# Will this change to a Trainium2 kernel pass its check?

The kernel runs 3 model parts in a row (qwen306, citri, f5) on the 8 cores of one Trainium2 chip. It is written with Tile and Bass and kept as a source tree under src/, which a build step joins into one file. The check builds it, runs it in the instruction-level simulator with the race detector on, and compares the outputs with a reference. The source before the change passes.

## The change

~~~diff
--- a/src/citri/conv.py
+++ b/src/citri/conv.py
@@ -31,10 +31,12 @@
     nc.scalar.copy(c[:, 3:], banks[1])
     return c, gained(ctx, 0, c, width)
 def gained(ctx, b, c, width):
-    out = ctx.sb(f"ln_cg{b}", [P, KD, width], BF16, plan.CG)
-    gain = ctx.kept[f"citri{b}"]["g_a_bf"].unsqueeze(2).to_broadcast([P, KD, width])
+    nc, w = ctx.nc, ctx.kept[f"citri{b}"]
+    out = ctx.sb(f"ln_cg{b}", [P, KD, width + 1], BF16, plan.CG)
+    nc.vector.tensor_copy(out[:, :, width:], w["b_a_bf"].unsqueeze(2))
+    gain = w["g_a_bf"].unsqueeze(2).to_broadcast([P, KD, width])
     for sl in (slice(0, 3), slice(3, KD)):
-        ctx.nc.vector.tensor_tensor(out[:, sl], c[:, sl], gain[:, sl], ALU.mult)
+        nc.vector.tensor_tensor(out[:, sl, :width], c[:, sl], gain[:, sl], ALU.mult)
     return out
 def centre(ctx, name, u, width, behind, repeats=()):
     nc, tiles = ctx.nc, [*range(KD), *repeats]
--- a/src/citri/ffn.py
+++ b/src/citri/ffn.py
@@ -1,4 +1,4 @@
-from src.citri import plan, taps
+from src.citri import plan
 from src.citri.config import FT, KD
 from src.common.base import F32, P
 from src.common.ffn import Ffn
@@ -8,22 +8,20 @@
 def run(ctx, b, c, cg, width):
     up, down = ([ctx.stream.take(f"{n}{b}_{j}") for j in range(3)] for n in ("cup", "cdown"))
     out = [ctx.bank(f"c_down{b}_{half}", [P, 3, width], F32, 4 + half) for half in range(2)]
-    matmuls, sums, used = taps.biases(ctx, b)
+    w = ctx.kept[f"citri{b}"]
     Ffn(
         ctx,
         f"citri_ffn{b}",
         c,
-        [cg[:, k, :] for k in range(KD)],
+        cg,
         lambda m, k: up[k // 2][:, k % 2, P * m : P * m + P],
         lambda m, n: down[m // 4][:, m % 4, P * n : P * n + P],
-        ctx.kept[f"citri{b}"]["up_bias"],
+        w["b_up"],
         FT,
-        (),
         dict(hid=plan.HID, sq=plan.SQ, rstd=plan.RSTD + 352, up=plan.UP),
         dict(up=0, var=6),
         [(out[0], range(3)), (out[1], range(3, KD))],
-        [*up, *down, *used, cg, ctx.kept["ones"], ctx.kept["eps"]],
-        (matmuls, sums),
+        [*up, *down, w["cols"].cols, ctx.kept["ones"], ctx.kept["eps"]],
     ).run()
     for n in ("cup", "cdown"):
         for j in range(3):
--- a/src/citri/squeeze.py
+++ b/src/citri/squeeze.py
@@ -14,7 +14,13 @@
         nc.tensor.matmul(ps, pool_bf[:, k : k + 1], w["w_sq"][:, k, :], start=k == 0, stop=k == KD - 1)
     mine = ctx.arena.const(f"sq_mine{b}", [1, SQ], F32)
     nc.vector.tensor_scalar(mine, ps, 1 / T, None, ALU.mult)
-    return ctx.broadcasts.gather(f"squeezed{b}", mine, "R p f -> S (R p) f")
+    every = ctx.broadcasts.gather(f"squeezed{b}", mine, "R p f -> S (R p) f")
+    ps = ctx.bank(f"sq_bias_sum{b}", [SQ, 1], F32, 7)
+    for k in range(KD):
+        nc.tensor.matmul(ps, w["w_sq"][:, k, :], w["b_down_bf"][:, k : k + 1], start=k == 0, stop=k == KD - 1)
+    w["sq_bias"] = ctx.arena.const(f"sq_bias{b}", [SQ, 1], F32)
+    nc.vector.tensor_tensor(w["sq_bias"], ps, w["b_sq_in"], ALU.add)
+    return every
 def gate(ctx, b, every):
     nc, w = ctx.nc, ctx.kept[f"citri{b}"]
     total = ctx.bank(f"sq_total{b}", [SQ, 1], F32, 7)
--- a/src/citri/taps.py
+++ b/src/citri/taps.py
@@ -1,5 +1,5 @@
 from src.citri import plan
-from src.citri.config import FT, KD, SQ, TAPS
+from src.citri.config import KD, SQ, TAPS
 from src.common.base import ACT, ALU, BF16, F32, P
 from src.common.vectors import Columns
 NAMES = ("taps", "g_a", "b_a", "b_up", "b_down", "ls")
@@ -32,22 +32,4 @@
     if i == 0:
         w["diag"] = ctx.sb(f"taps_diag{b}", [P, TAPS * KD, P], BF16, plan.DIAG + 7680 * b)
     ctx.nc.scalar.activation(w["diag"][:, i, :], ctx.kept["ident"], ACT.Copy, scale=w["taps"][:, i : i + 1])
-def biases(ctx, b):
-    nc, const, w = ctx.nc, ctx.arena.const, ctx.kept[f"citri{b}"]
-    up = [ctx.stream.take(f"cup{b}_{j}") for j in range(3)]
-    ps = ctx.bank(f"c_bias{b}", [P, FT + 1], F32, 7)
-    w["up_bias"], w["sq_bias"] = const(f"up_bias{b}", [P, FT], F32), const(f"sq_bias{b}", [SQ, 1], F32)
-    def matmuls():
-        for m in range(FT):
-            for k in range(KD):
-                lhs = up[k // 2][:, k % 2, P * m : P * m + P]
-                nc.tensor.matmul(ps[:, m : m + 1], lhs, w["b_a_bf"][:, k : k + 1], start=k == 0, stop=k == KD - 1)
-        for k in range(KD):
-            mm = nc.tensor.matmul(ps[:SQ, FT:], w["w_sq"][:, k, :], w["b_down_bf"][:, k : k + 1], start=k == 0, stop=k == KD - 1)
-        return mm
-    def sums():
-        nc.vector.tensor_tensor(w["up_bias"], ps[:, :FT], w["b_up"], ALU.add)
-        return nc.vector.tensor_tensor(w["sq_bias"], ps[:SQ, FT:], w["b_sq_in"], ALU.add)
-    tiles = [ps, w["up_bias"], w["sq_bias"], w["b_a_bf"], w["b_down_bf"], w["w_sq"], w["cols"].cols, w["b_sq_in"]]
-    return matmuls, sums, tiles
 
--- a/src/common/ffn.py
+++ b/src/common/ffn.py
@@ -2,34 +2,34 @@
 from src.common.base import ACT, ALU, BF16, F32, P
 LAG, BANKS = 3, 4
 class Ffn:
-    def __init__(self, ctx, name, c, x, up, down, bias, tiles, twice, at, banks, out, uses, late=None):
+    def __init__(self, ctx, name, c, x, up, down, bias, tiles, at, banks, out, uses):
         self.ctx, self.name, self.c, self.x, self.up, self.down, self.bias, self.tiles = ctx, name, c, x, up, down, bias, tiles
-        self.late = late
-        self.norm_tiles, self.out = [*range(c.shape[1]), *twice], out
-        self.width = w = c.shape[2]
+        self.n, self.width, self.out = c.shape[1], c.shape[2], out
+        w = self.width
         self.hid = ctx.sb(f"{name}_hid", [P, tiles, w], BF16, at["hid"])
         self.sq = ctx.sb(f"{name}_sq", list(c.shape), BF16, at["sq"])
         self.rstd = ctx.sb(f"{name}_rstd", [P, w], F32, at["rstd"])
+        self.sum = ctx.arena.const(f"{name}_bias", [P, tiles], F32)
         self.temps = [ctx.sb(f"{name}_up_n{i}", [P, w], F32, at["up"] + -(-4 * w // 32) * 32 * i) for i in range(BANKS)]
-        self.banks = [ctx.bank(f"{name}_up{i}", [P, w], F32, banks["up"] + i) for i in range(BANKS)]
+        self.banks = [ctx.bank(f"{name}_up{i}", [P, w + 1], F32, banks["up"] + i) for i in range(BANKS)]
         self.var = ctx.bank(f"{name}_var", [P, w], F32, banks["var"])
-        self.uses = [*uses, c, self.hid, self.sq, self.rstd, self.var, *self.temps, *self.banks, *(t for t, _ in out)]
+        self.uses = [*uses, c, x, self.hid, self.sq, self.rstd, self.sum, self.var, *self.temps, *self.banks, *(t for t, _ in out)]
         sem = ctx.tc.alloc_semaphore
         if "ffn_sems" not in ctx.kept:
-            ctx.kept["ffn_sems"] = [sem(f"ffn_{n}") for n in ("chain", "projected", "scaled", "activated", "finished", "late")]
-        self.chain, self.projected, self.scaled, self.activated, self.finished, self.lates = ctx.kept["ffn_sems"]
+            ctx.kept["ffn_sems"] = [sem(f"ffn_{n}") for n in ("chain", "projected", "scaled", "activated", "finished")]
+        self.chain, self.projected, self.scaled, self.activated, self.finished = ctx.kept["ffn_sems"]
     def project(self, m):
         pe = self.ctx.nc.tensor
         if m >= BANKS:
             pe.wait_ge(self.scaled, m - BANKS + 1)
-        for k, x in enumerate(self.x):
-            mm = pe.matmul(self.banks[m % BANKS], self.up(m, k), x, start=k == 0, stop=k == len(self.x) - 1)
+        for k in range(self.n):
+            mm = pe.matmul(self.banks[m % BANKS], self.up(m, k), self.x[:, k, :], start=k == 0, stop=k == self.n - 1)
         mm.then_inc(self.projected, 1)
     def variance(self):
-        pe, ones, last = self.ctx.nc.tensor, self.ctx.kept["ones"], len(self.norm_tiles) - 1
+        pe, ones = self.ctx.nc.tensor, self.ctx.kept["ones"]
         pe.wait_ge(self.chain, 1)
-        for i, k in enumerate(self.norm_tiles):
-            mm = pe.matmul(self.var, ones, self.sq[:, k, :], start=i == 0, stop=i == last)
+        for k in range(self.n):
+            mm = pe.matmul(self.var, ones, self.sq[:, k, :], start=k == 0, stop=k == self.n - 1)
         mm.then_inc(self.chain, 1)
     def accumulate(self, m):
         pe = self.ctx.nc.tensor
@@ -45,45 +45,39 @@
         act.use(self.ctx, act.LN_EXP)
         s.activation(self.sq, self.c, ACT.Square).then_inc(self.chain, 1)
         s.wait_ge(self.chain, 2)
-        s.activation(self.rstd, self.var, ACT.Ln, bias=self.ctx.kept["eps"], scale=1 / (P * len(self.norm_tiles))).then_inc(self.chain, 1)
+        s.activation(self.rstd, self.var, ACT.Ln, bias=self.ctx.kept["eps"], scale=1 / (P * self.n)).then_inc(self.chain, 1)
         s.wait_ge(self.chain, 3)
         s.activation(self.rstd, self.rstd, ACT.Exp, scale=-0.5).then_inc(self.chain, 1)
         act.use(self.ctx, act.GELU)
     def scale(self, m):
-        v = self.ctx.nc.vector
+        v, ps, w = self.ctx.nc.vector, self.banks[m % BANKS], self.width
         v.wait_ge(self.projected, m + 1)
+        v.tensor_tensor(self.sum[:, m : m + 1], ps[:, w:], self.bias[:, m : m + 1], ALU.add)
+        if m == 0:
+            v.wait_ge(self.chain, 4)
         if m >= BANKS:
             v.wait_ge(self.activated, m - BANKS + 1)
-        v.tensor_tensor(self.temps[m % BANKS], self.banks[m % BANKS], self.rstd, ALU.mult).then_inc(self.scaled, 1)
+        v.tensor_tensor(self.temps[m % BANKS], ps[:, :w], self.rstd, ALU.mult).then_inc(self.scaled, 1)
     def activate(self, m):
         s = self.ctx.nc.scalar
         s.wait_ge(self.scaled, m + 1)
-        bias = self.bias[:, m : m + 1]
+        bias = self.sum[:, m : m + 1]
         s.activation(self.hid[:, m, :], self.temps[m % BANKS], ACT.Gelu_apprx_tanh, bias=bias).then_inc(self.activated, 1)
     def run(self):
         n = self.tiles
         counts = {(self.chain, 4): [], (self.projected, n): [], (self.scaled, n): [], (self.activated, n): [], (self.finished, 1): self.uses}
-        if self.late:
-            counts[self.lates, 2] = []
         with self.ctx.tc.tile_critical(name=self.name, done=counts):
             for m in range(2):
                 self.project(m)
             self.variance()
-            if self.late:
-                self.late[0]().then_inc(self.lates, 1)
             for m in range(2, n + LAG):
                 if m < n:
                     self.project(m)
                 if m >= LAG:
                     self.accumulate(m - LAG)
             self.factor()
-            if self.late:
-                self.ctx.nc.vector.wait_ge(self.lates, 1)
-                self.late[1]().then_inc(self.lates, 1)
-                self.ctx.nc.scalar.wait_ge(self.lates, 2)
             for m in range(n):
                 self.activate(m)
-            self.ctx.nc.vector.wait_ge(self.chain, 4)
             for m in range(n):
                 self.scale(m)
 
--- a/src/f5/ffn.py
+++ b/src/f5/ffn.py
@@ -8,7 +8,7 @@
 def loads(ctx):
     return column_blocks("f5up", ctx.ins["f5_w_up"], 512) + row_blocks("f5down", ctx.ins["f5_w_down"], 4)
 def run(ctx, x1, c, h):
-    kept, bias = ctx.kept, ctx.kept["f5_up_bias"]
+    kept = ctx.kept
     up, down = ([ctx.stream.take(f"{n}{j}") for j in range(4)] for n in ("f5up", "f5down"))
     start = gate_base(ctx, "f5_y2", kept["mod"][5], [x1], kept["f5"]["b_down"])
     out = ctx.bank("f5_down", [P, KD, OWN], F32, 0)
@@ -16,16 +16,15 @@
         ctx,
         "f5_ffn",
         c,
-        [h[:, k, :] for k in range(KD)],
+        h,
         lambda m, k: up[m // 4][:, k, P * (m % 4) : P * (m % 4) + P],
         lambda m, n: down[m // 4][:, m % 4, P * n : P * n + P],
-        bias,
+        kept["f5"]["b_up"],
         FT,
-        (),
         dict(hid=plan.HID, sq=plan.SQ, rstd=plan.RSTD + 256, up=plan.UP),
         dict(up=3, var=2),
         [(out, range(KD))],
-        [*up, *down, h, bias, kept["ones"], kept["eps"]],
+        [*up, *down, kept["f5_cols"].cols, kept["ones"], kept["eps"]],
     ).run()
     for n in ("f5up", "f5down"):
         for j in range(4):
--- a/src/f5/oproj.py
+++ b/src/f5/oproj.py
@@ -46,7 +46,8 @@
     nc.vector.tensor_scalar(m, mean, 1 / D, None, ALU.mult)
     c = ctx.sb("f5_c2", [P, KD, OWN], BF16, plan.C)
     nc.vector.tensor_tensor(c, x1, m.unsqueeze(1).to_broadcast([P, KD, OWN]), ALU.subtract)
-    h = ctx.sb("f5_h2", [P, KD, OWN], BF16, plan.H)
-    nc.vector.tensor_tensor(h, c, wide(mod[4]), ALU.mult)
+    h = ctx.sb("f5_h2", [P, KD, OWN + 1], BF16, plan.H)
+    nc.vector.tensor_copy(h[:, :, OWN:], mod[3].unsqueeze(2))
+    nc.vector.tensor_tensor(h[:, :, :OWN], c, wide(mod[4]), ALU.mult)
     return x1, c, h
 
--- a/src/f5/plan.py
+++ b/src/f5/plan.py
@@ -20,7 +20,7 @@
 C = XBF + 1024
 SQ = C + 1024
 H = SQ + 1024
-UP = H + 1024
+UP = H + 1056
 HID = UP + 1024
 Y2 = HID + 2048
 T1 = Y2 + 1024
--- a/src/f5/prepare.py
+++ b/src/f5/prepare.py
@@ -1,7 +1,7 @@
 from src.common import turn
 from src.common.base import ACT, ALU, BF16, F32, P
 from src.f5 import plan
-from src.f5.config import FT, HD, KD, KN, SCALE, T, TT
+from src.f5.config import HD, KD, KN, SCALE, T, TT
 def load(ctx):
     nc, half = ctx.nc, HD // 2
     for i, name in enumerate(("cos", "sin")):
@@ -54,17 +54,4 @@
     nc.vector.tensor_scalar(bias[:, :1], bias[:, :1], SCALE, None, ALU.mult)
     ctx.stream.done("f5qkv")
     ctx.kept.update(w_eff=eff, qkv_bias=bias)
-def up_bias(ctx):
-    nc, const, mod = ctx.nc, ctx.arena.const, ctx.kept["mod"]
-    shift = const("up_shift_bf", [P, KD], BF16)
-    nc.vector.tensor_copy(shift, mod[3])
-    ps = ctx.bank("f5_up_bias", [P, FT], F32, 7)
-    for m in range(FT):
-        w = ctx.stream.take(f"f5up{m // 4}")
-        for k in range(KD):
-            lhs = w[:, k, P * (m % 4) : P * (m % 4) + P]
-            nc.tensor.matmul(ps[:, m : m + 1], lhs, shift[:, k : k + 1], start=k == 0, stop=k == KD - 1)
-    bias = const("f5_up_bias_sum", [P, FT], F32)
-    nc.vector.tensor_tensor(bias, ps, ctx.kept["f5"]["b_up"], ALU.add)
-    ctx.kept["f5_up_bias"] = bias
 
--- a/src/schedule.py
+++ b/src/schedule.py
@@ -67,8 +67,7 @@
     ctx.stream.start(behind=ctx.broadcasts.waits["normed1"])
     mod.columns(ctx)
     prepare.weights(ctx)
-    prepare.up_bias(ctx)
-    warm.matmuls(ctx, 4, 7)
+    warm.matmuls(ctx, 14, 7)
     heads = f5_attention.Attention(ctx)
     y1_output.run(ctx)
     enter.residual(ctx)
~~~

## Review

The diff widens ln_cg at plan.CG to width + 1 columns and leaves src/citri/plan.py untouched, while f5 gets UP moved by 32 bytes, from H + 1024 to H + 1056. Which lines of src/citri use the plan offsets, and which bytes follow CG in the citri plan?

~~~text
$ grep -rnE 'plan\.(CG|HID|SQ|RSTD|UP|C|DIAG|H|Y2|T1)\b|^[A-Z][A-Z0-9_, ]* = ' src/citri
src/citri/config.py:1:T, D, FF, SQ, TAPS = 640, 768, 1536, 96, 5
src/citri/config.py:2:KD, FT = D // 128, FF // 128
src/citri/config.py:3:OWN, HALO = 80, 4
src/citri/config.py:4:EPS = 1e-6
src/citri/config.py:5:WIDTH = (OWN + 2 * HALO, OWN + HALO, OWN)
src/citri/plan.py:2:C = WORK + 25 * 1024 - 896
src/citri/plan.py:3:CG = C + 1024
src/citri/plan.py:4:SQ = CG + 1024
src/citri/plan.py:5:RSTD = SQ + 1024
src/citri/plan.py:6:UP = RSTD + 704
src/citri/plan.py:7:HID = UP + 4 * 352
src/citri/plan.py:8:Y = HID + 2048
src/citri/plan.py:9:XB = Y + 2016
src/citri/plan.py:10:YB = XB + 2016
src/citri/plan.py:11:XBB = YB + 1024
src/citri/plan.py:12:CX = XBB + 1024
src/citri/plan.py:13:CY = CX + 960
src/citri/plan.py:14:U = CY + 960
src/citri/plan.py:15:X1 = U + 960
src/citri/plan.py:16:SMALL = X1 + 2016
src/citri/plan.py:17:NAT = SMALL + 512
src/citri/plan.py:18:DIAG = WORK
src/citri/plan.py:19:MISC = WORK + 54272
src/citri/conv.py:25:    high, low = (ctx.sb(f"minus_mean{i}", [1, width], BF16, plan.RSTD + 192 * i) for i in range(2))
src/citri/conv.py:29:    c = ctx.sb("ln_c0", [P, KD, width], BF16, plan.C)
src/citri/conv.py:34:    out = ctx.sb(f"ln_cg{b}", [P, KD, width], BF16, plan.CG)
src/citri/conv.py:44:    m = ctx.sb(f"ln_mean_{name}", [P, width], F32, plan.RSTD)
src/citri/conv.py:46:    c = ctx.sb(f"ln_c_{name}", [P, KD, width], BF16, plan.C)
src/citri/conv.py:52:    sq = ctx.sb(f"ln_sq_{name}", [P, KD, width], BF16, plan.SQ)
src/citri/conv.py:56:    rstd = ctx.sb(f"ln_rstd_{name}", [P, width], F32, plan.RSTD + 352)
src/citri/taps.py:5:NAMES = ("taps", "g_a", "b_a", "b_up", "b_down", "ls")
src/citri/taps.py:33:        w["diag"] = ctx.sb(f"taps_diag{b}", [P, TAPS * KD, P], BF16, plan.DIAG + 7680 * b)
src/citri/ffn.py:22:        dict(hid=plan.HID, sq=plan.SQ, rstd=plan.RSTD + 352, up=plan.UP),
~~~

The citri plan gives CG 1024 bytes before SQ, and WIDTH is 88, 84, 80; the lines did not show which width reaches ln_cg. The diff puts new tiles through ctx.arena.const, ctx.sb and ctx.bank. How does src/common/arena.py place those tiles, and what limits the const region?

~~~text
$ cat -n src/common/arena.py | sed -n '1,75p'
1	from contextlib import ExitStack
2	from concourse import mybir
3	BANK = 2048
4	RING_SLOT, RING_SLOTS = 8192, 12
5	RING = 0
6	EARLY_SLOTS = 7
7	LATE = RING + EARLY_SLOTS * RING_SLOT
8	CONST = RING + RING_SLOT * RING_SLOTS
9	CONST_BYTES = 10240
10	WORK = CONST + CONST_BYTES
11	LIMIT = 192 * 1024
12	VECTOR_ROWS = LIMIT - 1024
13	RECEIVE = VECTOR_ROWS - 19136
14	def nbytes(shape, dtype):
15	    size = mybir.dt.size(dtype)
16	    for n in shape[1:]:
17	        size *= n
18	    return size
19	class Arena:
20	    def __init__(self, tc):
21	        self.tc, self.stack = tc, ExitStack()
22	        self.sbuf = self.stack.enter_context(tc.sbuf_pool(name="arena", bufs=1))
23	        self.psum = self.stack.enter_context(tc.psum_pool(name="banks", bufs=1))
24	        self.const_at = CONST
25	        self.count = 0
26	    def close(self):
27	        self.stack.close()
28	    def tag(self):
29	        self.count += 1
30	        return f"t{self.count}"
31	    def sb(self, name, shape, dtype, at):
32	        assert at % 32 == 0 and at + nbytes(shape, dtype) <= LIMIT, (name, at)
33	        return self.sbuf.tile(list(shape), dtype, name=name, tag=self.tag(), offset=at)
34	    def const(self, name, shape, dtype):
35	        at = self.const_at
36	        self.const_at += -(-nbytes(shape, dtype) // 32) * 32
37	        assert self.const_at <= CONST + CONST_BYTES, name
38	        return self.sb(name, shape, dtype, at)
39	    def bank(self, name, shape, dtype, bank):
40	        return self.psum.tile(list(shape), dtype, name=name, tag=self.tag(), offset=bank * BANK)
~~~

sb (31-33) places a tile at a fixed offset; const (34-38) adds rounded bytes up to 10240, and bank (39-40) places a PSUM tile at bank * 2048; tag release is not shown there. In f5 the diff moves UP by 32 bytes. Which f5 offsets come after UP?

~~~text
$ cat -n src/f5/plan.py | sed -n '1,50p'
1	from src.common.arena import WORK
2	TRIG = WORK + 59648
3	COS = TRIG + 3072
4	WEFF = WORK + 17408
5	N1 = WORK + 28 * 1024
6	Y1T = N1 + 960
7	LANDING = WORK
8	Y1G = WORK
9	QK = WORK + 8192
10	QR = QK + 2048
11	TMP = QR + 2048
12	V = TMP + 4096
13	PROB = WORK + 44 * 1024
14	PT = PROB + 3072
15	MIXS = PT + 8192
16	SMALL = MIXS + 1024
17	XB = WORK + 25 * 1024
18	X1 = XB + 2048
19	XBF = X1 + 2048
20	C = XBF + 1024
21	SQ = C + 1024
22	H = SQ + 1024
23	UP = H + 1024
24	HID = UP + 1024
25	Y2 = HID + 2048
26	T1 = Y2 + 1024
27	NAT = T1 + 2048
28	RSTD = NAT + 2048
~~~

The lines gave RSTD as the last f5 offset and no tile sizes; the shifted RSTD is WORK + 42016, so the regions after it decide. The diff moves the sq_bias matmuls and sum into squeeze on bank 7. In src/citri/squeeze.py, where is sq_bias read, what else holds bank 7, and where does the gather stand?

~~~text
$ cat -n src/citri/squeeze.py | sed -n '1,50p'
1	from src.citri import plan
2	from src.citri.config import KD, OWN, SQ, T
3	from src.common.base import ACT, ALU, AX, BF16, F32, P
4	def send(ctx, b, y, skip):
5	    nc, w = ctx.nc, ctx.kept[f"citri{b}"]
6	    pool = ctx.sb(f"pool{b}", [P, KD], F32, plan.SMALL)
7	    pool_bf = ctx.sb(f"pool_bf{b}", [P, KD], BF16, plan.SMALL + 32)
8	    for half in range(2):
9	        sl = slice(3 * half, 3 * half + 3)
10	        nc.vector.tensor_reduce(pool[:, sl], y[half][:, :, skip : skip + OWN], AX.X, ALU.add)
11	    nc.vector.tensor_copy(pool_bf, pool)
12	    ps = ctx.bank(f"squeezed{b}", [1, SQ], F32, 7)
13	    for k in range(KD):
14	        nc.tensor.matmul(ps, pool_bf[:, k : k + 1], w["w_sq"][:, k, :], start=k == 0, stop=k == KD - 1)
15	    mine = ctx.arena.const(f"sq_mine{b}", [1, SQ], F32)
16	    nc.vector.tensor_scalar(mine, ps, 1 / T, None, ALU.mult)
17	    return ctx.broadcasts.gather(f"squeezed{b}", mine, "R p f -> S (R p) f")
18	def gate(ctx, b, every):
19	    nc, w = ctx.nc, ctx.kept[f"citri{b}"]
20	    total = ctx.bank(f"sq_total{b}", [SQ, 1], F32, 7)
21	    nc.tensor.matmul(total, every, ctx.kept["one8"], start=True, stop=True)
22	    nc.vector.tensor_scalar(w["squeezed"][:SQ, :], total, w["sq_bias"], 0.0, ALU.add, ALU.max)
23	    ex = ctx.bank(f"excited{b}", [P, KD], F32, 6)
24	    for n in range(KD):
25	        nc.tensor.matmul(ex[:, n : n + 1], w["w_ex"][:, P * n : P * n + P], w["squeezed"], start=True, stop=True)
26	    t = ctx.sb(f"gate_{b}", [P, KD], F32, plan.SMALL + 64)
27	    nc.scalar.activation(t, ex, ACT.Tanh, scale=0.5)
28	    return t
~~~

The diff changes the order in src/schedule.py from up_bias plus 4 warm matmuls to 14 warm matmuls on bank 7, and moves bias sums elsewhere. In that file, in which order are the convolution, the FFN, squeeze and gate of both blocks called?

~~~text
$ cat -n src/schedule.py | sed -n '30,109p'
30	    load.start(ctx)
31	    consts.build(ctx)
32	    act.use(ctx, act.EXP)
33	    ctx.stream.add(oproj.loads(ctx) + mlp.loads(ctx) + citri_ffn.loads(ctx, 0) + mod.loads(ctx))
34	    ctx.stream.add(citri_ffn.loads(ctx, 1) + prepare.loads(ctx))
35	    ctx.stream.add(f5_oproj.loads(ctx) + f5_ffn.loads(ctx))
36	    kept["vec"] = Columns(ctx, "qwen", ["qwen306_g_m"], vector_rows(0))
37	    ctx.stream.start(EARLY_SLOTS)
38	    consts.flags(ctx)
39	def qwen(ctx):
40	    heads, att = qkv.Qkv(ctx), attention.Attention(ctx)
41	    steps = att.steps({})
42	    tables = [lambda: load.tables(ctx, slice(0, 4)), lambda: load.tables(ctx, slice(4, 8))]
43	    heads.run(merge({0: [lambda: load.gain_rows(ctx)]}, spread(tables, 1, 2), spread([steps.step] * 4, 9)))
44	    qkv.load_own(ctx)
45	    ctx.stream.start(until="f5down0")
46	    small_loads(ctx)
47	    steps.run()
48	    qkv.keep_own(ctx)
49	    ctx.kept["vec"].turn(3)
50	    oproj.run(ctx, att.recv)
51	    vectors = [lambda: taps.vectors(ctx, 0), lambda: taps.vectors(ctx, 1), lambda: mod.vectors(ctx), lambda: mod.condition(ctx)]
52	    build = [lambda i=i, b=b: taps.matrix(ctx, b, i) for b in range(2) for i in range(30)]
53	    in_step = merge(spread(vectors, 6), spread(build[:28], 10, each=2))
54	    in_down = {0: build[28:40], 1: build[40:52], 2: [*build[52:], lambda: prepare.widen(ctx)], 4: [lambda: prepare.tables(ctx)]}
55	    mlp.Mlp(ctx).run(in_step, in_down)
56	def small_loads(ctx):
57	    for b in range(2):
58	        taps.load(ctx, b, vector_rows(1 + b))
59	    mod.load(ctx, vector_rows(3))
60	    prepare.load(ctx)
61	def citri(ctx):
62	    blocks.first(ctx, ctx.kept["y0T"][:, :6, 48:], lambda: mod.run(ctx), lambda: output.run(ctx))
63	    blocks.second(ctx, lambda: warm.matmuls(ctx, 5, 7))
64	def f5(ctx):
65	    kept = ctx.kept
66	    enter.run(ctx)
67	    ctx.stream.start(behind=ctx.broadcasts.waits["normed1"])
68	    mod.columns(ctx)
69	    prepare.weights(ctx)
70	    prepare.up_bias(ctx)
71	    warm.matmuls(ctx, 4, 7)
72	    heads = f5_attention.Attention(ctx)
73	    y1_output.run(ctx)
74	    enter.residual(ctx)
75	    send = heads.run()
76	    recv = ctx.broadcasts.scatter("f5_mix", send.rearrange("p (s t) -> p s t", s=8), hold=True)
77	    ctx.broadcasts.close()
78	    x = kept["f5_x"].rearrange("p t k -> p k t")
79	    base = f5_oproj.gate_base(ctx, "f5_x1", kept["mod"][2], [x, x[:, :2]], kept["f5"]["b_o"])
80	    warm.matmuls(ctx, 8, 7)
81	    kept["to_first"].store(behind=ctx.broadcasts.waits["f5_mix"])
82	    f5_ffn.output(ctx, f5_ffn.run(ctx, *f5_oproj.run(ctx, recv, base)))
~~~

squeeze.py 22 reads sq_bias in gate, 12 and 20 hold bank 7, the gather closes send; schedule.py 61-63 delegates the block order to blocks. The diff reads b_a_bf, b_down_bf, mod[3] and f5_cols at new moments. Where are these tiles and the callers of gained, send and gate defined?

~~~text
$ grep -rnE 'f5_cols|_bf"\] =|_bf\{|b_sq_in|sq_bias|Ffn\(|gained\(|squeeze\.|citri_ffn\.run|ffn\.run|"mod"\]|mod=|kept\[f"citri\{b\}"\] =|def columns|def centre|"w_sq"' src
src/citri/squeeze.py:7:    pool_bf = ctx.sb(f"pool_bf{b}", [P, KD], BF16, plan.SMALL + 32)
src/citri/squeeze.py:14:        nc.tensor.matmul(ps, pool_bf[:, k : k + 1], w["w_sq"][:, k, :], start=k == 0, stop=k == KD - 1)
src/citri/squeeze.py:22:    nc.vector.tensor_scalar(w["squeezed"][:SQ, :], total, w["sq_bias"], 0.0, ALU.add, ALU.max)
src/citri/conv.py:32:    return c, gained(ctx, 0, c, width)
src/citri/conv.py:33:def gained(ctx, b, c, width):
src/citri/conv.py:39:def centre(ctx, name, u, width, behind, repeats=()):
src/citri/taps.py:14:    b_sq = const(f"b_sq_in{b}", [SQ, 1], BF16)
src/citri/taps.py:17:    ctx.kept[f"citri{b}"] = dict(cols=cols, w_sq=w_sq, w_ex=w_ex, b_sq_in=b_sq)
src/citri/taps.py:26:        w[n + "_bf"] = const(f"{n}_bf{b}", list(w[n].shape), BF16)
src/citri/taps.py:39:    w["up_bias"], w["sq_bias"] = const(f"up_bias{b}", [P, FT], F32), const(f"sq_bias{b}", [SQ, 1], F32)
src/citri/taps.py:46:            mm = nc.tensor.matmul(ps[:SQ, FT:], w["w_sq"][:, k, :], w["b_down_bf"][:, k : k + 1], start=k == 0, stop=k == KD - 1)
src/citri/taps.py:50:        return nc.vector.tensor_tensor(w["sq_bias"], ps[:SQ, FT:], w["b_sq_in"], ALU.add)
src/citri/taps.py:51:    tiles = [ps, w["up_bias"], w["sq_bias"], w["b_a_bf"], w["b_down_bf"], w["w_sq"], w["cols"].cols, w["b_sq_in"]]
src/citri/ffn.py:12:    Ffn(
src/citri/blocks.py:32:    y = ffn.run(ctx, 0, c, cg, width)
src/citri/blocks.py:33:    every = squeeze.send(ctx, 0, y, 2)
src/citri/blocks.py:39:    t = squeeze.gate(ctx, 0, every)
src/citri/blocks.py:46:    cg = conv.gained(ctx, 1, c, OWN)
src/citri/blocks.py:49:    y = ffn.run(ctx, 1, c, cg, OWN)
src/citri/blocks.py:50:    every = squeeze.send(ctx, 1, y, 0)
src/citri/blocks.py:57:    combine(ctx, y1, both, half, squeeze.gate(ctx, 1, every))
src/schedule.py:79:    base = f5_oproj.gate_base(ctx, "f5_x1", kept["mod"][2], [x, x[:, :2]], kept["f5"]["b_o"])
src/schedule.py:82:    f5_ffn.output(ctx, f5_ffn.run(ctx, *f5_oproj.run(ctx, recv, base)))
src/f5/mod.py:7:    ctx.kept["f5_cols"] = Columns(ctx, "f5", [f"f5_{n}" for n in NAMES], rows_at)
src/f5/mod.py:9:    cols = ctx.kept["f5_cols"]
src/f5/mod.py:35:def columns(ctx):
src/f5/mod.py:37:    mod = ctx.kept["mod"] = [flat[:, 8 * j : 8 * j + 8] for j in range(6)]
src/f5/ffn.py:13:    start = gate_base(ctx, "f5_y2", kept["mod"][5], [x1], kept["f5"]["b_down"])
src/f5/ffn.py:15:    Ffn(
src/f5/ffn.py:33:    return gated(ctx, "f5_y2", out, kept["mod"][5], start, BF16, plan.Y2)
src/f5/prepare.py:37:    nc, mod, vec = ctx.nc, ctx.kept["mod"], ctx.kept["f5"]
src/f5/prepare.py:58:    nc, const, mod = ctx.nc, ctx.arena.const, ctx.kept["mod"]
src/f5/oproj.py:29:    nc, kept, stream, mod = ctx.nc, ctx.kept, ctx.stream, ctx.kept["mod"]
~~~

blocks.py 32-57 has the calls of ffn.run, send and gate; taps.py 14 and 26 put b_sq_in and the _bf columns in const, and mod (mod.py 37) is cut from one tile, flat. What stands between send and gate in blocks.py on bank 7, and which width reaches conv and ffn in block 0?

~~~text
$ cat -n src/citri/blocks.py | sed -n '10,70p'
10	        nc.vector.tensor_scalar(half[:, k, :], y[k // 3][:, k % 3, :], w["b_down"][:, sl], w["half_ls"][:, sl], ALU.add, ALU.mult)
11	    return half
12	def both_of(ctx, b, half, x, width):
13	    both = ctx.sb(f"c_both{b}", [P, KD, width], F32, plan.XB)
14	    ctx.nc.vector.tensor_tensor(both, x, half, ALU.add)
15	    return both
16	def combine(ctx, out, both, half, t):
17	    for k in range(KD):
18	        ctx.nc.vector.scalar_tensor_tensor(out[:, k, :], half[:, k, :], t[:, k : k + 1], both[:, k, :], ALU.mult, ALU.add)
19	def convolved(ctx, name, x, at, at_out, banks):
20	    nc, width = ctx.nc, WIDTH[1]
21	    xb = ctx.sb(f"c_{name}_bf", [P, KD, width], BF16, at)
22	    nc.vector.tensor_copy(xb, x)
23	    for end, flag in ((slice(0, 2), "not_first"), (slice(width - 2, width), "not_last")):
24	        nc.vector.tensor_scalar(xb[:, :, end], xb[:, :, end], ctx.kept[flag], None, ALU.mult)
25	    out = ctx.sb(f"c_{name}_conv", [P, KD, OWN], BF16, at_out)
26	    for i, u in enumerate(conv.conv(ctx, 1, name, xb, OWN, banks)):
27	        nc.scalar.copy(out[:, 3 * i : 3 * i + 3], u)
28	    return out
29	def first(ctx, x, meanwhile, behind):
30	    width = WIDTH[1]
31	    c, cg = conv.first_input(ctx, x, width)
32	    y = ffn.run(ctx, 0, c, cg, width)
33	    every = squeeze.send(ctx, 0, y, 2)
34	    meanwhile()
35	    half = half_of(ctx, 0, y, width)
36	    cy = convolved(ctx, "half", half, plan.YB, plan.CY, (0, 1))
37	    both = both_of(ctx, 0, half, x[:, :, 2 : 2 + width], width)
38	    cx = convolved(ctx, "both", both, plan.XBB, plan.CX, (2, 3))
39	    t = squeeze.gate(ctx, 0, every)
40	    behind()
41	    u = ctx.sb("c_u1", [P, KD, OWN], BF16, plan.U)
42	    combine(ctx, u, cx, cy, t)
43	    ctx.kept.update(c_u1=u, c_parts=(both, half, t))
44	def second(ctx, meanwhile):
45	    c = conv.centre(ctx, "c1", ctx.kept["c_u1"], OWN, lambda: warm.matmuls(ctx, 3, 6))
46	    cg = conv.gained(ctx, 1, c, OWN)
47	    both, half, t = ctx.kept["c_parts"]
48	    x1 = ctx.sb("c_x1", [P, KD, OWN], F32, plan.X1)
49	    y = ffn.run(ctx, 1, c, cg, OWN)
50	    every = squeeze.send(ctx, 1, y, 0)
51	    combine(ctx, x1, both[:, :, 2 : 2 + OWN], half[:, :, 2 : 2 + OWN], t)
52	    half = half_of(ctx, 1, y, OWN)
53	    both = both_of(ctx, 1, half, x1, OWN)
54	    meanwhile()
55	    warm.matmuls(ctx, 3, 7)
56	    y1 = ctx.arena.const("y1T", [P, KD, OWN], BF16)
57	    combine(ctx, y1, both, half, squeeze.gate(ctx, 1, every))
58	    ctx.kept["y1T"] = y1
~~~

Block 0 passes width 84 (blocks.py 30), so cg is 6 * 85 * 2 = 1020 bytes of 1024; between send and gate Tile orders bank 7 by program order, likely. Which f5 tiles sit at the shifted offsets UP to RSTD and at H?

~~~text
$ grep -rnE 'plan\.|^[A-Z][A-Z0-9_, ]* = |ctx\.sb\(' src/f5
src/f5/config.py:1:T, D, HD, FF = 512, 1024, 64, 2048
src/f5/config.py:2:KD, KN, TT, FT = D // 128, 6, T // 128, FF // 128
src/f5/config.py:3:OWN = T // 8
src/f5/config.py:4:EPS = 1e-6
src/f5/config.py:5:SCALE = 0.125
src/f5/plan.py:2:TRIG = WORK + 59648
src/f5/plan.py:3:COS = TRIG + 3072
src/f5/plan.py:4:WEFF = WORK + 17408
src/f5/plan.py:5:N1 = WORK + 28 * 1024
src/f5/plan.py:6:Y1T = N1 + 960
src/f5/plan.py:7:LANDING = WORK
src/f5/plan.py:8:Y1G = WORK
src/f5/plan.py:9:QK = WORK + 8192
src/f5/plan.py:10:QR = QK + 2048
src/f5/plan.py:11:TMP = QR + 2048
src/f5/plan.py:12:V = TMP + 4096
src/f5/plan.py:13:PROB = WORK + 44 * 1024
src/f5/plan.py:14:PT = PROB + 3072
src/f5/plan.py:15:MIXS = PT + 8192
src/f5/plan.py:16:SMALL = MIXS + 1024
src/f5/plan.py:17:XB = WORK + 25 * 1024
src/f5/plan.py:18:X1 = XB + 2048
src/f5/plan.py:19:XBF = X1 + 2048
src/f5/plan.py:20:C = XBF + 1024
src/f5/plan.py:21:SQ = C + 1024
src/f5/plan.py:22:H = SQ + 1024
src/f5/plan.py:23:UP = H + 1024
src/f5/plan.py:24:HID = UP + 1024
src/f5/plan.py:25:Y2 = HID + 2048
src/f5/plan.py:26:T1 = Y2 + 1024
src/f5/plan.py:27:NAT = T1 + 2048
src/f5/plan.py:28:RSTD = NAT + 2048
src/f5/mod.py:5:NAMES = ("cond", "b_mod", "b_q", "b_k", "b_v", "b_o", "b_up", "b_down")
src/f5/enter.py:15:        n = ctx.sb(f"f5_n{i}", [P, 3, OWN], BF16, plan.N1 + 480 * i)
src/f5/enter.py:21:    out = ctx.sb(f"n_all{i}", [P, 3, T], BF16, plan.Y1G + 3072 * i)
src/f5/enter.py:28:    y1 = ctx.sb("y1_by_position", [P, OWN, KN], BF16, plan.Y1T)
src/f5/enter.py:30:    to_owner = p2p.Exchange(ctx, "y1", ctx.sb("f5_x", [P, T // CORES, KN], BF16, ROWS), p2p.owners(OWN, T // CORES))
src/f5/attention.py:26:        q = ctx.sb(f"f5_q{i}", [P, T], BF16, plan.QK + 1024 * i)
src/f5/attention.py:29:    v = ctx.sb("f5_v", [P, TT, P], BF16, plan.V)
src/f5/attention.py:35:    a, b, r = (ctx.sb(f"f5_rope_{n}", shape, BF16, at) for n, at in (("a", plan.TMP), ("b", plan.TMP + 2048), ("r", plan.QR)))
(60 lines in all)
~~~

The list was cut at 40 of 60 lines before oproj and ffn; it did show V at TT * P * 2 bytes and f5_x at ROWS. Which tiles with which shapes use H, UP, HID, Y2, T1, NAT, RSTD, PROB, WEFF and MISC, and does the last shifted one stay below PROB at WORK + 45056?

~~~text
$ grep -rnE 'plan\.(H|UP|HID|Y2|T1|NAT|RSTD|PROB|WEFF|MISC|XB|X1|XBF)\b|flat = |ROWS = ' src
src/citri/output.py:9:    mine = ctx.sb("y1_rows", [OWN, KD, P], BF16, plan.NAT)
src/citri/conv.py:25:    high, low = (ctx.sb(f"minus_mean{i}", [1, width], BF16, plan.RSTD + 192 * i) for i in range(2))
src/citri/conv.py:44:    m = ctx.sb(f"ln_mean_{name}", [P, width], F32, plan.RSTD)
src/citri/conv.py:56:    rstd = ctx.sb(f"ln_rstd_{name}", [P, width], F32, plan.RSTD + 352)
src/citri/taps.py:8:    at = plan.MISC + 2688 * b
src/citri/ffn.py:22:        dict(hid=plan.HID, sq=plan.SQ, rstd=plan.RSTD + 352, up=plan.UP),
src/citri/blocks.py:13:    both = ctx.sb(f"c_both{b}", [P, KD, width], F32, plan.XB)
src/citri/blocks.py:48:    x1 = ctx.sb("c_x1", [P, KD, OWN], F32, plan.X1)
src/qwen/mlp.py:14:        self.hid = ctx.sb("hid", [P, 2 * FT, OWN], BF16, plan.HID)
src/qwen/plan.py:7:OWN_ROWS = XT
src/qwen/attention.py:31:        self.prob[n] = self.ctx.sb(f"p{n}", list(s.shape), BF16, plan.PROB + (n % plan.PROB_BUFS) * 2048)
src/qwen/load.py:11:    g_a = ctx.sb("g_a_in", [P, KD], BF16, plan.PROB)
src/qwen/oproj.py:12:    x1 = ctx.sb("x1", [P, KD, OWN], F32, plan.X1)
src/qwen/oproj.py:39:    rstd = ctx.sb("rstd_m", [P, OWN], F32, plan.RSTD)
src/common/arena.py:12:VECTOR_ROWS = LIMIT - 1024
src/common/vectors.py:11:            flat = ap[:] if len(ap.shape) == 1 else ap[:, :].flatten()
src/common/exchange.py:17:ROWS = RECEIVE + 14016
src/f5/mod.py:36:    flat = ctx.kept["mod_every"].rearrange("p r m -> p (r m)")
src/f5/attention.py:58:        self.prob[n] = self.ctx.sb(f"f5_p{n}", [P, T], BF16, plan.PROB + 1024 * (n % 3))
src/f5/ffn.py:25:        dict(hid=plan.HID, sq=plan.SQ, rstd=plan.RSTD + 256, up=plan.UP),
src/f5/ffn.py:33:    return gated(ctx, "f5_y2", out, kept["mod"][5], start, BF16, plan.Y2)
src/f5/ffn.py:37:    mine = ctx.sb("y2_rows", [OWN, KD, P], BF16, plan.NAT)
src/f5/prepare.py:39:    eff = ctx.sb("w_eff", [P, KN, 3 * P], BF16, plan.WEFF)
src/f5/oproj.py:14:    start = ctx.sb(f"{name}_start", [P, KD, OWN], F32, plan.XB)
src/f5/oproj.py:22:    t = ctx.sb(f"{name}_t", [P, KD, OWN], F32, plan.T1)
src/f5/oproj.py:39:    x1 = gated(ctx, "f5_x1", ps, mod[2], start, F32, plan.X1)
src/f5/oproj.py:40:    xb = ctx.sb("f5_x1_bf", [P, KD, OWN], BF16, plan.XBF)
src/f5/oproj.py:45:    m = ctx.sb("f5_m2", [P, OWN], F32, plan.RSTD)
src/f5/oproj.py:49:    h = ctx.sb("f5_h2", [P, KD, OWN], BF16, plan.H)
~~~

Yes: RSTD + 256 + 256 ends at WORK + 42528, below PROB at WORK + 45056, and h takes 1040 of 1056 bytes. In scale, the sum carries no increment and only the later multiply raises scaled. Do the docs say whether an engine's later increment covers its earlier instructions?

~~~text
$ grep -rnE 'in order|program order|same engine|own engine|in-order|earlier instruction|pipelin' docs
(library or docs, not printed)
~~~

The docs grep did not settle it; it pointed to docs/trainium-docs/engines/02-vector-engine.md 313, which says the gap between vector operations is a pipeline flush and no visibility fence, and refers to semaphores. Do the lines around 313 say when an unsignalled write, such as sum in scale, is visible to another engine?

~~~text
$ cat -n docs/trainium-docs/engines/02-vector-engine.md | sed -n '298,345p'
(library or docs, not printed)
~~~

Line 325 reports from trn2 that, in relaxed ordering and without a semaphore in between, a Vector instruction can read stale data of the one just ahead of it despite the flush, and 331-342 define a held Vector instruction; sum and multiply in scale start at quadrant 0 and appear unheld. After line 345 of that file, may an unheld multiply signal before the sum's write, or can such a pair hang?

~~~text
$ cat -n docs/trainium-docs/engines/02-vector-engine.md | sed -n '345,415p'
(library or docs, not printed)
~~~

Lines 345-357 of 02-vector-engine.md let a hang arise only behind an instruction with two SBUF tensor inputs whose start quadrants differ; sum and multiply in scale each read PSUM for one input. They did not show whether a later increment covers an earlier Vector write. That stays open, as do warm.matmuls with 14, Tile's bank tags and the stream takes. Does the changed kernel pass?

## Verdict

1. The change appends the shift as an extra column to cg and h, so each up matmul yields its bias column; scale adds b_up into sum, activate reads it. The late bias matmuls leave the FFN, and their semaphore goes.
2. Bytes: blocks.py 30 passes width 84, so cg is 6 * 85 * 2 = 1020 of 1024 bytes. h is 8 * 65 * 2 = 1040 of 1056. The shifted f5 rstd ends at WORK + 42016 + 256 + 256 = WORK + 42528, below PROB at WORK + 45056.
3. Const (arena.py 34-38): the _bf columns and b_sq_in live there (taps.py 14, 26). One 32-byte rounded up_shift_bf disappears; the bias tiles keep their sizes.
4. sq_bias is now made in send, before gate reads it (blocks.py 33 and 39, 50 and 57). w_sq is read at squeeze.py 14 just before. Bank 7 has successive holders; Tile likely orders them.
5. Orders: the Vector wait for chain 4 now follows the first sum, which needs projected 1. The first two projections precede the variance, so no cycle appears.
6. Heaviest risk: sum has no increment; ScalarE reads it after scaled, and PE overwrites the bank after scaled. Formerly up_bias had no increment either, before lates. Vector completion in order likely covers both, but no read line proves it. It weighs as open, likely harmless.
7. Also open: the warm count of 14 and stream takes, likely harmless.

Forecast: passes.

## The check

~~~text
tile_stack_qwen306_citri_f5.py: 41 modules, 1543 lines
Relative error of output 0 in the simulator: 3.406e-03
Relative error of output 1 in the simulator: 3.855e-03
Relative error of output 2 in the simulator: 4.764e-03
1 passed
~~~

## What the pass rests on

The changed kernel passed, with relative errors up to 4.764e-03; that does not show which order carries it. The sum in scale has no increment and stands before the multiply that raises scaled. In src/common/ffn.py as it now stands, which lines surround it, and what do activate and project wait for?

~~~text
$ cat -n src/common/ffn.py | sed -n '20,84p'
20	        self.chain, self.projected, self.scaled, self.activated, self.finished = ctx.kept["ffn_sems"]
21	    def project(self, m):
22	        pe = self.ctx.nc.tensor
23	        if m >= BANKS:
24	            pe.wait_ge(self.scaled, m - BANKS + 1)
25	        for k in range(self.n):
26	            mm = pe.matmul(self.banks[m % BANKS], self.up(m, k), self.x[:, k, :], start=k == 0, stop=k == self.n - 1)
27	        mm.then_inc(self.projected, 1)
28	    def variance(self):
29	        pe, ones = self.ctx.nc.tensor, self.ctx.kept["ones"]
30	        pe.wait_ge(self.chain, 1)
31	        for k in range(self.n):
32	            mm = pe.matmul(self.var, ones, self.sq[:, k, :], start=k == 0, stop=k == self.n - 1)
33	        mm.then_inc(self.chain, 1)
34	    def accumulate(self, m):
35	        pe = self.ctx.nc.tensor
36	        pe.wait_ge(self.activated, m + 1)
37	        for ps, outputs in self.out:
38	            for i, n in enumerate(outputs):
39	                first, last = m == 0 and i == 0, m == self.tiles - 1
40	                mm = pe.matmul(ps[:, i, :], self.down(m, n), self.hid[:, m, :], start=first, stop=last, skip_group_check=True)
41	        if m == self.tiles - 1:
42	            mm.then_inc(self.finished, 1)
43	    def factor(self):
44	        s = self.ctx.nc.scalar
45	        act.use(self.ctx, act.LN_EXP)
46	        s.activation(self.sq, self.c, ACT.Square).then_inc(self.chain, 1)
47	        s.wait_ge(self.chain, 2)
48	        s.activation(self.rstd, self.var, ACT.Ln, bias=self.ctx.kept["eps"], scale=1 / (P * self.n)).then_inc(self.chain, 1)
49	        s.wait_ge(self.chain, 3)
50	        s.activation(self.rstd, self.rstd, ACT.Exp, scale=-0.5).then_inc(self.chain, 1)
51	        act.use(self.ctx, act.GELU)
52	    def scale(self, m):
53	        v, ps, w = self.ctx.nc.vector, self.banks[m % BANKS], self.width
54	        v.wait_ge(self.projected, m + 1)
55	        v.tensor_tensor(self.sum[:, m : m + 1], ps[:, w:], self.bias[:, m : m + 1], ALU.add)
56	        if m == 0:
57	            v.wait_ge(self.chain, 4)
58	        if m >= BANKS:
59	            v.wait_ge(self.activated, m - BANKS + 1)
60	        v.tensor_tensor(self.temps[m % BANKS], ps[:, :w], self.rstd, ALU.mult).then_inc(self.scaled, 1)
61	    def activate(self, m):
62	        s = self.ctx.nc.scalar
63	        s.wait_ge(self.scaled, m + 1)
64	        bias = self.sum[:, m : m + 1]
65	        s.activation(self.hid[:, m, :], self.temps[m % BANKS], ACT.Gelu_apprx_tanh, bias=bias).then_inc(self.activated, 1)
66	    def run(self):
67	        n = self.tiles
68	        counts = {(self.chain, 4): [], (self.projected, n): [], (self.scaled, n): [], (self.activated, n): [], (self.finished, 1): self.uses}
69	        with self.ctx.tc.tile_critical(name=self.name, done=counts):
70	            for m in range(2):
71	                self.project(m)
72	            self.variance()
73	            for m in range(2, n + LAG):
74	                if m < n:
75	                    self.project(m)
76	                if m >= LAG:
77	                    self.accumulate(m - LAG)
78	            self.factor()
79	            for m in range(n):
80	                self.activate(m)
81	            for m in range(n):
82	                self.scale(m)
~~~

Line 55 writes sum before line 60 multiplies and raises scaled; lines 63-65 make ScalarE wait for scaled before reading the column, and line 24 makes PE wait for scaled before refilling the bank. Does the kernel fail when the sum follows the multiply that carries the increment?

In src/common/ffn.py scale writes the column of sum at line 55 before the multiply at line 60 raises scaled. That Vector order guards two accesses: ScalarE reads the column as bias after scaled reaches m + 1 (lines 63-65), and PE refills the bank, its last column included, after scaled (line 24). With the sum behind the multiply, scaled no longer covers it, so ScalarE should read the column while nothing orders its write, and the race detector should report it.

~~~diff
--- a/src/common/ffn.py
+++ b/src/common/ffn.py
@@ -52,12 +52,12 @@
     def scale(self, m):
         v, ps, w = self.ctx.nc.vector, self.banks[m % BANKS], self.width
         v.wait_ge(self.projected, m + 1)
-        v.tensor_tensor(self.sum[:, m : m + 1], ps[:, w:], self.bias[:, m : m + 1], ALU.add)
         if m == 0:
             v.wait_ge(self.chain, 4)
         if m >= BANKS:
             v.wait_ge(self.activated, m - BANKS + 1)
         v.tensor_tensor(self.temps[m % BANKS], ps[:, :w], self.rstd, ALU.mult).then_inc(self.scaled, 1)
+        v.tensor_tensor(self.sum[:, m : m + 1], ps[:, w:], self.bias[:, m : m + 1], ALU.add)
     def activate(self, m):
         s = self.ctx.nc.scalar
         s.wait_ge(self.scaled, m + 1)
~~~

The build should succeed and the run should fail with a data race in the citri_ffn0 block, between the Vector write of the sum column and the ScalarE activation that reads it as bias.

~~~text
tile_stack_qwen306_citri_f5.py: 41 modules, 1543 lines
E   concourse.bass_interp.WorkerRaceCondition: Worker process crashed during simulation: 1 (exit code 1), 2 (exit code 1), 4 (exit code 1), 5 (exit code 1), 6 (exit code 1), 7 (exit code 1), 8 (exit code 1)
E   Worker 1 raised bass_rust.RaceCondition: Single-core race (core 0)
E   READ(citri_ffn0_bias_3456) without proper synchronization with prior op WRITE(citri_ffn0_bias_3456) which is DVE instruction #259, but this READ is only synchronized with DVE instructions through #258.
E   Prior Instruction I-3673 : DVE TensorTensor out=[dt.float32@citri_ffn0_bias_3456_set:[[12, 128], [1, 1]]] in=[dt.float32@citri_ffn0_up0_3461_set+84:[[85, 128], [1, 1]], dt.float32@citri0_cols_2106_set+42:[[66, 128], [1, 1]]] op=AluOpType.add  layer=timed_kernel
E   Current Instruction I-3647 : ACT Activation wait:S[ffn_scaled]>=1 out=[dt.bfloat16@citri_ffn0_hid_3453_set:[[1008, 128], [1, 84]]] in=[dt.float32@citri_ffn0_up_n0_3457_set:[[84, 128], [1, 84]], dt.float32@citri_ffn0_bias_3456_set:[[12, 128], [1, 1]], 1, 0] func=ActivationFunctionType.Gelu_apprx_tanh  update:S[ffn_activated]++1 layer=timed_kernel
E   Prior WRITE AP: PhysicalAccessPattern(ap=[[12, 128], [1, 1]], offset=0, dtype=dt.float32, dynamic_ap_info=None, memref='citri_ffn0_bias_3456', memsetref='citri_ffn0_bias_3456_set', shape_register=None, bass_ap=None)
E   Current READ AP: PhysicalAccessPattern(ap=[[12, 128], [1, 1]], offset=0, dtype=dt.float32, dynamic_ap_info=None, memref='citri_ffn0_bias_3456', memsetref='citri_ffn0_bias_3456_set', shape_register=None, bass_ap=None)
E   Shadow view of prior WRITE:1556
E   Shadow view of current READ:1556
E   Prior Instruction Traceback:
E     File "test_sim_stack_qwen306_citri_f5.py", line 1161, in test_tile_stack_qwen306_citri_f5
E       _rtest()
E     File "test_sim_stack_qwen306_citri_f5.py", line 867, in test_tile_stack_qwen306_citri_f5
E       _ret = tile_stack_qwen306_citri_f5_kernel(tc, ins, outs)
E     File "src/main.py:9, in tile_stack_qwen306_citri_f5_kernel
E       schedule__run(tc, ins, outs)
E     File "src/schedule.py:22, in schedule__run
E       schedule__citri(ctx)
E     File "src/schedule.py:62, in schedule__citri
E       citri_blocks__first(ctx, ctx.kept["y0T"][:, :6, 48:], lambda: f5_mod__run(ctx), lambda: qwen_output__run(ctx))
E     File "src/citri/blocks.py:32, in citri_blocks__first
E       y = citri_ffn__run(ctx, 0, c, cg, width)
E     File "src/citri/ffn.py:25, in citri_ffn__run
E       ).run()
E     File "src/common/ffn.py:82, in run
E       self.scale(m)
E     File "src/common/ffn.py:60, in scale
E       v.tensor_tensor(self.sum[:, m : m + 1], ps[:, w:], self.bias[:, m : m + 1], common_base__ALU.add)
E   Current Instruction Traceback:
E     File "test_sim_stack_qwen306_citri_f5.py", line 1161, in test_tile_stack_qwen306_citri_f5
E       _rtest()
E     File "test_sim_stack_qwen306_citri_f5.py", line 867, in test_tile_stack_qwen306_citri_f5
E       _ret = tile_stack_qwen306_citri_f5_kernel(tc, ins, outs)
E     File "src/main.py:9, in tile_stack_qwen306_citri_f5_kernel
E       schedule__run(tc, ins, outs)
E     File "src/schedule.py:22, in schedule__run
E       schedule__citri(ctx)
E     File "src/schedule.py:62, in schedule__citri
E       citri_blocks__first(ctx, ctx.kept["y0T"][:, :6, 48:], lambda: f5_mod__run(ctx), lambda: qwen_output__run(ctx))
E     File "src/citri/blocks.py:32, in citri_blocks__first
...
E     File "src/common/ffn.py:65, in activate
E       s.activation(self.hid[:, m, :], self.temps[m % common_ffn__BANKS], common_base__ACT.Gelu_apprx_tanh, bias=bias).then_inc(self.activated, 1)
E   caused by RuntimeError: in instruction I-3647: OpDebugInfo(OpDebugInfoData { op_name: None, tensorizer_id: None, filename: Some("tile_stack_qwen306_citri_f5.py"), lineno: Some(331), bass_funcname: Some("common_ffn__Ffn.activate"), kernel_name: Some("test_tile_stack_qwen306_citri_f5:timed_kernel"), 
E   (The other workers' errors are in this exception's `raised`, and on stderr.)
1 failed
~~~

## Why

In src/common/ffn.py, scale writes a column of sum on the Vector engine (line 55) before the multiply that raises scaled (line 60); activate makes ScalarE wait for scaled to reach m + 1 before reading that column as bias (lines 63-65). The check passed in this order. With the sum moved behind the multiply, the run failed with RaceCondition on citri_ffn0_bias: the read was synchronized with DVE instructions through #258, and the write was #259. The runs do not isolate PE's refill of the bank (line 24) or sq_bias in squeeze.py. In the citri FFN, before and after the change, the bias was written on the Vector engine ahead of a Vector instruction whose increment ScalarE awaited before reading it; with the write behind that instruction, the run failed.

Read before the verdict: src/common/arena.py:1-75, src/f5/plan.py:1-50, src/citri/squeeze.py:1-50, src/schedule.py:30-109, src/citri/blocks.py:10-70, docs/trainium-docs/engines/02-vector-engine.md:298-345, docs/trainium-docs/engines/02-vector-engine.md:345-415.
